# Will this change to a Trainium2 kernel pass its check?

The kernel runs 3 model parts in a row (swinl, fnetl, tinyllama) on the 8 cores of one Trainium2 chip. It is written with Tile and Bass and kept as a source tree under src/, which a build step joins into one file. The check builds it, runs it in the instruction-level simulator with the race detector on, and compares the outputs with a reference. The source before the change passes.

## The change

~~~diff
--- a/src/common/consts.py
+++ b/src/common/consts.py
@@ -6,6 +6,8 @@
     ("eighth", "x2", 16128, [128, 128], BF16),
     ("flip", "const", 768, [128, 32], BF16),
     ("ones", "const", 832, [1, 128], BF16),
+    ("pr_src", "const", 7520, [128, 2], F32),
+    ("pr_dst", "x2", 27488 - 256, [128, 16], F32),
     ("neg_half", "const", 1088, [128, 2], F32),
     ("tiny", "const", 1120, [128, 8], F32),
     ("mean8", "const", 6656, [128, 128], F32),
@@ -20,6 +22,7 @@
     g, t, pool = k.nc.gpsimd, k.t, k.pool
     k.at["tiny"] = pool.mark(g.memset(t["tiny"][:], 0.0))
     g.memset(t["neg_half"][:], -0.5)
+    k.at["pr_src"] = pool.mark(g.memset(t["pr_src"][:], 0.0))
     k.at["ones"] = pool.mark(g.memset(t["ones"][:], 1.0))
     pool.then(g.memset(t["ident"][:], 0.0))
     k.at["ident"] = pool.mark(diagonal(k, t["ident"][:], -1, 0))
--- a/src/common/exchange.py
+++ b/src/common/exchange.py
@@ -10,4 +10,8 @@
         k.at[name] = got, i.ins.remote_sem_inc()
         k.at[name + "_sent"] = sent, k.nc.gpsimd.remote_dma_broadcast_local_sem_inc
         k.sent.append(k.at[name + "_sent"])
+    def probe(self, i, *marks):
+        k = self.k
+        self.send(f"probe{i}", k.t["pr_dst"][:, 2 * i : 2 * i + 2], k.t["pr_src"][:16, :], k.at["pr_src"], *marks, repeat="R b f -> S (R b) f")
+        k.pool.wait(k.at[f"probe{i}_sent"])
 
--- a/src/common/stream.py
+++ b/src/common/stream.py
@@ -32,6 +32,7 @@
             k.sp.wait((self.ring[i], 16 * turn))
         k.nc.sync.dma_start(out=dst, in_=src).then_inc(self.ring[i], 16)
         self.begun.append((self.ring[i], 16 * (turn + 1)))
+        self.last = (self.ring[i], 16 * (turn + 1))
         if name:
             k.at[name], self.begun = self.begun, []
         return name
--- a/src/schedule.py
+++ b/src/schedule.py
@@ -62,6 +62,7 @@
     nc.gpsimd.remote_dma_hostgen_rebase()
     ln_in.transposed(k)
     consts.windows(k)
+    k.exchange.probe(0, k.at["w_v"])
     k.rank_pool = nc.gpsimd.partition_id()
 def second_loads(k):
     swinl_loads.block(k, k.rank_pool, k.at["s2"])
@@ -72,7 +73,9 @@
     k.exchange.send("x_got", k.t["x_got"][:], k.t["x_own"][:], k.at["x_own"], rearrange="R (S b) f -> S (R b) f")
     nc.scalar.preload_act_table(ACT.Gelu_apprx_tanh)
     fnetl_loads.channels(k, "sin_d", k.pool_side, k.rank_pool)
+    k.exchange.probe(1, k.at["sin_t"])
     k.stream.pieces(3, k.at["mix_got2_sent"], k.at["x_got_sent"])
+    w3 = k.stream.last
     consts.one_hot(k, 7)
     tables.spread(k, 2)
     consts.mean8(k, 3)
@@ -92,6 +95,7 @@
     ln_mid.transposed(k)
     ln_mid.send(k, "h2c")
     ln_mid.to_channels(k)
+    k.exchange.probe(2, w3)
     tables.transpose(k, (4, 5, 6))
     warm(k, 10, 7, hot(k, "w_v"))
     ln_mid.send(k, "h2de", k.at["h2cg"])
@@ -99,7 +103,9 @@
     k.pe.wait(k.at["w_up1"])
     warm(k, 8, 7, hot(k))
     mlp.up(k, "c", (4, 5, 6))
+    w2 = k.stream.last
     mlp.down_channels(k, (0, 1, 7))
+    k.exchange.probe(3, w2)
     fourier.begin(k)
     mlp.up(k, "d", (4, 5, 6))
     warm(k, 2, 0, hot(k))
@@ -123,9 +129,12 @@
     tokens.add(k, "yf", 2, 3, 6)
     tokens.first(k, 2, 3, 6, tokens.nothing, tokens.nothing, lambda: mlp.down(k, "d", 0, 0, 3, k.act))
     k.stream.pieces(3, k.at["yf2"])
+    w3 = k.stream.last
     tokens.send_transposed(k, "xT2", "x1hi", "xT2", 2, 3, 7, k.dve)
+    k.exchange.probe(4, w3)
     tokens.low_part(k, 2)
     k.stream.pieces(6, k.at["xT2_sent"])
+    w6 = k.stream.last
     tokens.begin_first(k, 0, 2, 2)
     gate_up.fold(k, 0)
     mlp.up(k, "e", (4, 5, 0))
@@ -134,6 +143,7 @@
     fnetl_mlp.down(k, 2, 2, 4, both)
     fnetl_mlp.send(k, 2)
     tokens.send_transposed(k, "xT01", "x1hi", "xT01", 0, 2, 7, k.dve)
+    k.exchange.probe(5, w6)
     mlp.down(k, "d", 0, 1, 3, k.act)
     for j, (batch, i) in enumerate((("d", 1), ("d", 2), ("e", 0), ("e", 1))):
         for n in range(2):
@@ -161,7 +171,9 @@
             fnetl_mlp.down_half(k, a, 0, n, (6, 2)[a] + n)
         fnetl_mlp.send(k, a, k.at["z"])
     mlp.finish(k, 6, k.at["y0c0"], k.at["y0c1"])
+    k.exchange.probe(6, k.at["w_up7"])
     mlp.send_rows(k)
+    k.exchange.probe(7, k.at["w_dn3_5"])
     gate_up.fold(k, 5, 6, 7)
     gate_up.matmuls(k, range(4))
     inputs.rows(k, 3)
~~~

## Review

The change adds eight probe broadcasts, two tiles pr_src and pr_dst, and a field last on the stream. The first question is how exchange.py builds send, its semaphores and its waits, since each probe passes through it.

~~~text
$ cat -n src/common/exchange.py | sed -n '1,40p'
1	class Exchange:
2	    def __init__(self, k):
3	        self.k, self.n = k, 0
4	    def send(self, name, dst, src, *after, **form):
5	        k, tc = self.k, self.k.tc
6	        got, sent = tc.alloc_semaphore(f"got_{self.n}", fresh=True), tc.alloc_semaphore(f"sent_{self.n}")
7	        self.n += 1
8	        k.pool.wait(*after)
9	        i = k.nc.gpsimd.remote_dma_broadcast_einops(dst, src, remote_sem=got, local_sem=sent, **form)
10	        k.at[name] = got, i.ins.remote_sem_inc()
11	        k.at[name + "_sent"] = sent, k.nc.gpsimd.remote_dma_broadcast_local_sem_inc
12	        k.sent.append(k.at[name + "_sent"])
~~~

exchange.py gives every send a got semaphore marked fresh and a sent semaphore, appended to k.sent. The stream gains a field last holding a ring semaphore and a count. The question here is how the ring is sized and whether a later turn on the same semaphore can blur the wait.

~~~text
$ cat -n src/common/stream.py | sed -n '1,70p'
1	RING = 4
2	HEAD = 10
3	PIECE = 4096
4	class Stream:
5	    def __init__(self, k):
6	        self.k, self.n, self.queue, self.begun = k, 0, [], []
7	        self.ring = [k.tc.alloc_semaphore(f"load_{i}") for i in range(RING + HEAD)]
8	    def add(self, loads):
9	        for name, dst, src in loads:
10	            rows = dst.shape[1] if len(dst.shape) == 3 else 1
11	            step = rows
12	            while step > 1 and 2 * step * dst.shape[-1] > PIECE:
13	                step = -(-step // 2)
14	            for lo in range(0, rows, step):
15	                hi = min(lo + step, rows)
16	                part = (dst, src) if rows == 1 else (dst[:, lo:hi, :], src[:, lo:hi, :])
17	                self.queue.append((name if hi == rows else None, *part))
18	    def until(self, last, *after):
19	        self.k.sp.wait(*after)
20	        while self.issue() != last:
21	            pass
22	    def pieces(self, n, *after):
23	        self.k.sp.wait(*after)
24	        for _ in range(n):
25	            self.issue()
26	    def issue(self):
27	        k = self.k
28	        name, dst, src = self.queue.pop(0)
29	        i, turn = (RING + self.n, 0) if self.n < HEAD else ((self.n - HEAD) % RING, (self.n - HEAD) // RING)
30	        self.n += 1
31	        if turn:
32	            k.sp.wait((self.ring[i], 16 * turn))
33	        k.nc.sync.dma_start(out=dst, in_=src).then_inc(self.ring[i], 16)
34	        self.begun.append((self.ring[i], 16 * (turn + 1)))
35	        if name:
36	            k.at[name], self.begun = self.begun, []
37	        return name
38	class Side:
39	    def __init__(self, k, lane, name):
40	        self.k, self.lane, self.name, self.n = k, lane, name, 0
41	    def load(self, parts, *after):
42	        sem = self.k.tc.alloc_semaphore(f"{self.name}_{self.n}")
43	        self.n += 1
44	        self.lane.wait(*after)
45	        for dst, src in parts:
46	            self.lane.e.dma_start(out=dst, in_=src).then_inc(sem, 16)
47	        return sem, 16 * len(parts)
~~~

The probes are placed in schedule.py. The question here is what stands before and after the first of them in program order.

~~~text
$ cat -n src/schedule.py | sed -n '1,80p'
1	from src import stores
2	from src.common import consts
3	from src.common.kernel import Kernel
4	from src.common.types import ACT
5	from src.common.warm import warm
6	from src.fnetl import fourier
7	from src.fnetl import loads as fnetl_loads
8	from src.fnetl import mlp as fnetl_mlp
9	from src.fnetl import plan as fnetl_plan
10	from src.fnetl import tables, tokens
11	from src.swinl import attention, ln_in, ln_mid
12	from src.swinl import loads as swinl_loads
13	from src.swinl import mix, mlp, oproj
14	from src.swinl import plan as swinl_plan
15	from src.tinyllama import down, gate_up, inputs
16	from src.tinyllama import loads as tiny_loads
17	from src.tinyllama import plan as tiny_plan
18	def run(tc, ins, outs):
19	    k = Kernel(tc, ins)
20	    k.put_dram(swinl_plan.DRAM + fnetl_plan.DRAM + tiny_plan.DRAM)
21	    for plan in (consts.PLAN, swinl_plan.PLAN, fnetl_plan.PLAN, tiny_plan.PLAN):
22	        k.put(plan)
23	    done = {}
24	    with tc.tile_critical(name="stack", done=done):
25	        start(k)
26	        swinl(k)
27	        fnetl(k)
28	        tinyllama(k)
29	        k.close(done, stores.arrivals(k))
30	    stores.run(k, outs)
31	def hot(k, name="w_up1"):
32	    return k.t[name][:].rearrange("p k c -> p (k c)")[:, :512]
33	def start(k):
34	    nc, t = k.nc, k.t
35	    for loads in (
36	        swinl_loads.stream(k),
37	        swinl_loads.stream_out(k),
38	        swinl_loads.stream_mlp(k),
39	        fnetl_loads.stream_tables(k),
40	        fnetl_loads.stream(k),
41	        tiny_loads.stream_gate_up(k),
42	        tiny_loads.stream_down(k),
43	    ):
44	        k.stream.add(loads)
45	    nc.scalar.preload_act_table(ACT.Exp)
46	    swinl_loads.small(k)
47	    k.stream.until("w_v")
48	    swinl_loads.tables(k, k.sp_side, 1, 2)
49	    k.stream.until("w_dn1")
50	    swinl_loads.small_late(k)
51	    fnetl_loads.small(k)
52	    tiny_loads.small(k)
53	    k.stream.until("sin_t")
54	    consts.first(k)
55	    k.pe.wait(k.at["ident"])
56	    warm(k, 46, 7, t["ident"], 128)
57	    ln_in.normalize(k)
58	    ln_in.columns(k)
59	    warm(k, 8, 7, t["ident"], 128)
60	    consts.reversal(k)
61	    k.at["v_ones"] = k.pool.mark(nc.gpsimd.memset(t["v"][:, :, :, 32:33], 1.0))
62	    nc.gpsimd.remote_dma_hostgen_rebase()
63	    ln_in.transposed(k)
64	    consts.windows(k)
65	    k.rank_pool = nc.gpsimd.partition_id()
66	def second_loads(k):
67	    swinl_loads.block(k, k.rank_pool, k.at["s2"])
68	    fnetl_loads.channels(k, "cos_d", k.pool_side, k.rank_pool)
69	def swinl(k):
70	    nc = k.nc
71	    attention.run(k, lambda: second_loads(k))
72	    k.exchange.send("x_got", k.t["x_got"][:], k.t["x_own"][:], k.at["x_own"], rearrange="R (S b) f -> S (R b) f")
73	    nc.scalar.preload_act_table(ACT.Gelu_apprx_tanh)
74	    fnetl_loads.channels(k, "sin_d", k.pool_side, k.rank_pool)
75	    k.stream.pieces(3, k.at["mix_got2_sent"], k.at["x_got_sent"])
76	    consts.one_hot(k, 7)
77	    tables.spread(k, 2)
78	    consts.mean8(k, 3)
79	    inputs.gain(k, 7)
80	    oproj.begin(k)
~~~

The diff places pr_src at const 7520 and pr_dst at x2 27232. The question here is which tiles of the plans lie in x2 or in const.

~~~text
$ grep -rnE '"(x2|const)"' src
src/swinl/plan.py:11:    ("colb", "const", 1152, [128, 48], BF16),
src/swinl/plan.py:12:    ("rows", "const", 1248, [6, 128], BF16),
src/swinl/plan.py:13:    ("cols", "const", 1504, [128, 60], F32),
src/swinl/plan.py:14:    ("b_o", "const", 1760, [1, 768], BF16),
src/swinl/plan.py:15:    ("b_dn1", "const", 3296, [1, 768], BF16),
src/swinl/plan.py:16:    ("st1", "const", 4832, [128, 2, 12], F32),
src/swinl/plan.py:17:    ("mv1", "const", 4928, [128, 2, 4], F32),
src/swinl/plan.py:18:    ("mx", "const", 4960, [128, 6, 4], F32),
src/swinl/plan.py:19:    ("rs", "const", 5056, [128, 3, 8], F32),
src/swinl/plan.py:20:    ("st2", "const", 5152, [128, 12], F32),
src/swinl/plan.py:21:    ("mv2", "const", 5216, [128, 4], F32),
src/swinl/plan.py:36:    ("x1", "x2", 0, [128, 768], F32),
src/swinl/plan.py:37:    ("xn2", "x2", 3072, [128, 768], BF16),
src/swinl/plan.py:38:    ("y0", "x2", 4608, [128, 768], BF16),
src/swinl/plan.py:39:    ("h2c", "x2", 6144, [128, 6, 48], BF16),
src/swinl/plan.py:40:    ("h2de", "x2", 6720, [128, 480], BF16),
src/swinl/plan.py:49:    ("hide", "x2", 21856, [128, 3, 2, 128], BF16),
src/common/arena.py:3:    "const": 7680,
src/common/arena.py:11:    "x2": 27488,
src/common/consts.py:3:    ("ident", "const", 0, [128, 128], BF16),
src/common/consts.py:4:    ("wsel", "const", 256, [128, 256], BF16),
src/common/consts.py:5:    ("wsel12", "x2", 16384, [96, 180], BF16),
src/common/consts.py:6:    ("eighth", "x2", 16128, [128, 128], BF16),
src/common/consts.py:7:    ("flip", "const", 768, [128, 32], BF16),
src/common/consts.py:8:    ("ones", "const", 832, [1, 128], BF16),
src/common/consts.py:9:    ("neg_half", "const", 1088, [128, 2], F32),
src/common/consts.py:10:    ("tiny", "const", 1120, [128, 8], F32),
src/common/consts.py:11:    ("mean8", "const", 6656, [128, 128], F32),
src/common/consts.py:12:    ("dev8", "const", 5600, [128, 128], F32),
src/common/consts.py:13:    ("mod16", "x2", 16896, [16, 128], BF16),
src/common/consts.py:14:    ("mod12", "x2", 17152, [12, 96], BF16),
src/common/consts.py:15:    ("blk8", "x2", 17408, [8, 128], BF16),
src/tinyllama/plan.py:6:    ("g_rows", "const", 7168, [16, 128], BF16),
src/tinyllama/plan.py:7:    ("g_col", "const", 7424, [128, 16], F32),
src/tinyllama/plan.py:8:    ("ms", "const", 7488, [128, 8], F32),
src/tinyllama/plan.py:16:    ("part3", "x2", 23392, [128, 2048], BF16),
src/tinyllama/plan.py:19:    ("red3", "x2", 17760, [96, 2048], BF16),
src/fnetl/plan.py:7:    ("rows2", "x2", 14848, [8, 5, 128], BF16),
src/fnetl/plan.py:10:    ("gains", "x2", 13824, [128, 4, 128], BF16),
src/fnetl/plan.py:11:    ("b_up2b", "const", 5280, [128, 4], BF16),
(42 lines in all)
~~~

The first 80 lines of schedule.py show the places of probes 0 and 1. The question here is what stands around probes 2 to 5.

~~~text
$ cat -n src/schedule.py | sed -n '80,159p'
80	    oproj.begin(k)
81	    warm(k, 10, 6, hot(k, "w_v"))
82	    mix.transpose(k, 0, 4)
83	    ln_in.more_columns(k)
84	    mix.transpose(k, 1, 5)
85	    oproj.add(k, 0)
86	    mix.transpose(k, 2, 3)
87	    oproj.add(k, 1)
88	    oproj.residual(k)
89	    oproj.add(k, 2)
90	    warm(k, 4, 7, hot(k, "w_v"))
91	    ln_mid.normalize(k)
92	    ln_mid.transposed(k)
93	    ln_mid.send(k, "h2c")
94	    ln_mid.to_channels(k)
95	    tables.transpose(k, (4, 5, 6))
96	    warm(k, 10, 7, hot(k, "w_v"))
97	    ln_mid.send(k, "h2de", k.at["h2cg"])
98	    k.stream.pieces(2, k.at["h2cg"], k.at["x1_1"], *(k.at[f"mix_got{m}_sent"] for m in range(3)))
99	    k.pe.wait(k.at["w_up1"])
100	    warm(k, 8, 7, hot(k))
101	    mlp.up(k, "c", (4, 5, 6))
102	    mlp.down_channels(k, (0, 1, 7))
103	    fourier.begin(k)
104	    mlp.up(k, "d", (4, 5, 6))
105	    warm(k, 2, 0, hot(k))
106	def fnetl(k):
107	    t, both = k.t, (k.dve, k.act)
108	    k.stream.pieces(2, k.at["redc2_sent"])
109	    for i in range(3):
110	        fourier.add(k, i)
111	    warm(k, 2, 0, hot(k))
112	    fourier.send_rows(k)
113	    fourier.positions(k, 2, 1, 7, k.act)
114	    warm(k, 2, 0, hot(k))
115	    fourier.channels(k, 2, 0, both)
116	    fourier.send(k, 2)
117	    fourier.positions(k, 0, 2, 2, k.dve)
118	    warm(k, 5, 7, hot(k))
119	    tokens.begin_first(k, 2, 3, 6)
120	    for a in range(2):
121	        fourier.channels(k, a, (4, 0)[a], both)
122	        fourier.send(k, a)
123	    tokens.add(k, "yf", 2, 3, 6)
124	    tokens.first(k, 2, 3, 6, tokens.nothing, tokens.nothing, lambda: mlp.down(k, "d", 0, 0, 3, k.act))
125	    k.stream.pieces(3, k.at["yf2"])
126	    tokens.send_transposed(k, "xT2", "x1hi", "xT2", 2, 3, 7, k.dve)
127	    tokens.low_part(k, 2)
128	    k.stream.pieces(6, k.at["xT2_sent"])
129	    tokens.begin_first(k, 0, 2, 2)
130	    gate_up.fold(k, 0)
131	    mlp.up(k, "e", (4, 5, 0))
132	    tokens.add(k, "yf", 0, 2, 2)
133	    tokens.first(k, 0, 2, 2, lambda: fnetl_mlp.up(k, "xT2", (4, 5, 0, 1)), tokens.nothing, tokens.nothing)
134	    fnetl_mlp.down(k, 2, 2, 4, both)
135	    fnetl_mlp.send(k, 2)
136	    tokens.send_transposed(k, "xT01", "x1hi", "xT01", 0, 2, 7, k.dve)
137	    mlp.down(k, "d", 0, 1, 3, k.act)
138	    for j, (batch, i) in enumerate((("d", 1), ("d", 2), ("e", 0), ("e", 1))):
139	        for n in range(2):
140	            mlp.down(k, batch, i, n, (0, 1, 4, 5)[(2 * j + n) % 4], (k.act, k.dve)[n])
141	    for a in range(2):
142	        tokens.low_part(k, a)
143	    tokens.begin_second(k, 2, 3, 6)
144	    mlp.send_parts(k, k.at["red2_2"])
145	    tokens.add(k, "red2_", 2, 3, 6)
146	    tokens.second_statistics(k, 2, 3, 6, tokens.nothing, lambda: mlp.critical_rows(k, 0, 0), lambda: mlp.critical_rows(k, 1, 1))
147	    tokens.second(k, 2, 3, 6)
148	    warm(k, 2, 7, hot(k))
149	    tokens.send_transposed(k, "z", "y1o", "xT2", 2, 3, 7, k.dve)
150	    k.stream.pieces(1, k.at["red5_sent"])
151	    k.stream.until("w_dn3_5", k.at["z_sent"])
152	    inputs.squares(k)
153	    inputs.scale(k, 6)
154	    gate_up.fold(k, 1, 2)
155	    fnetl_mlp.up(k, "xT01", (2, 3, 0, 1))
156	def tinyllama(k):
157	    inputs.sort(k)
158	    gate_up.fold(k, 3, 4)
159	    for a in range(2):
~~~

The question here is what follows the last probes up to the end of schedule.py.

~~~text
$ cat -n src/schedule.py | sed -n '160,220p'
160	        for n in range(2):
161	            fnetl_mlp.down_half(k, a, 0, n, (6, 2)[a] + n)
162	        fnetl_mlp.send(k, a, k.at["z"])
163	    mlp.finish(k, 6, k.at["y0c0"], k.at["y0c1"])
164	    mlp.send_rows(k)
165	    gate_up.fold(k, 5, 6, 7)
166	    gate_up.matmuls(k, range(4))
167	    inputs.rows(k, 3)
168	    gate_up.matmuls(k, (4, 5))
169	    gate_up.matmuls(k, (6, 7), (0,))
170	    gate_up.silu(k, 0)
171	    gate_up.matmuls(k, (6, 7), (1,))
172	    gate_up.silu(k, 1)
173	    down.residual(k, (0, 1))
174	    tokens.begin_second(k, 0, 2, 3)
175	    gate_up.transpose(k, 0, 2)
176	    down.residual(k, (2, 3))
177	    down.matmuls(k, range(3))
178	    gate_up.transpose(k, 1, 4)
179	    tokens.add(k, "red2_", 0, 2, 3)
180	    tokens.second_statistics(k, 0, 2, 3, lambda: down.matmuls(k, (3,)), lambda: down.matmuls(k, (4,)), lambda: down.matmuls(k, (5,)))
181	    tokens.second(k, 0, 2, 3)
182	    for a in range(2):
183	        tokens.send_rows(k, a)
184	    k.rank = k.nc.sync.partition_id()
185	    down.sums(k)
~~~

part3 at x2 23392 with 4096 bytes per row reaches 27488, so it covers pr_dst at 27232 to 27296; pr_src at const 7520 starts where ms ends. The question here is how the zones sit in SBUF.

~~~text
$ cat -n src/common/arena.py | sed -n '1,80p'
1	from src.common.types import F32
2	ZONES = {
3	    "const": 7680,
4	    "w_in": 24576,
5	    "w_o": 9216,
6	    "w_mlp1": 9216,
7	    "w_dft": 32768,
8	    "w_mlp2": 16384,
9	    "w_l3": 69632,
10	    "out": 13312,
11	    "x2": 27488,
12	}
13	class Arena:
14	    def __init__(self, nc):
15	        self.nc, at, self.base = nc, 0, {}
16	        total = sum(ZONES.values())
17	        self.slab = nc.alloc_sbuf_tensor("arena_slab", [128, total // 4], F32)
18	        start = nc.sbuf_base - total
19	        for zone, size in ZONES.items():
20	            self.base[zone] = start + at
21	            at += size
22	        self.psum = nc.alloc_psum_tensor("arena_psum", [128, 8 * 512], F32)
23	        self.span = {}
24	    def put(self, name, zone, offset, shape, dtype):
25	        size = 4 if dtype == F32 else 2
26	        for n in shape[1:]:
27	            size *= n
28	        assert offset % 32 == 0 and offset + size <= ZONES[zone], (name, offset, size)
29	        t = self.nc.alloc_sbuf_tensor_at(name, list(shape), dtype, offset=self.base[zone] + offset)
30	        self.span[name] = self.base[zone] + offset, self.base[zone] + offset + size
31	        return t
32	    def aliases(self, name):
33	        lo, hi = self.span[name]
34	        return [n for n, (a, b) in self.span.items() if n != name and a < hi and lo < b]
35	    def bank(self, b, n=1, dtype=F32):
36	        ap = self.psum[:, b * 512 : (b + n) * 512]
37	        return ap if dtype == F32 else ap.bitcast(dtype)
~~~

The overlap of part3 with pr_dst is a data race hazard. The question here is where part3 is written, read or rearranged.

~~~text
$ grep -rnE 'part3|part\{|"part|red3' src
src/swinl/mlp.py:34:    done = copy(k, lane, t["part5"][:, g, c], out)
src/swinl/mlp.py:36:    k.at.setdefault(f"part5_{g}", []).append(done)
src/swinl/mlp.py:55:        done.append(copy(k, lane, t["partc"][:, j, :], k.arena.bank(b)[:, :384]))
src/swinl/mlp.py:58:            dst, src = (t[name][:, j - 1 : j + 1, :].rearrange("p k r -> p (k r)") for name in ("redc", "partc"))
src/swinl/mlp.py:61:    k.exchange.send("red5", k.t["red5"][:], k.t["part5"][:], *(k.at[f"part5_{g}"] for g in range(5)), *after, rearrange="R (S b) g c -> S (R b) g c")
src/swinl/plan.py:43:    ("partc", "w_l3", 51968, [128, 6, 384], BF16),
src/swinl/plan.py:48:    ("part5", "w_in", 9984, [128, 5, 768], BF16),
src/tinyllama/down.py:23:    done = copy(k, lane, t["part3"][:, c], k.arena.bank(BANKS[n]))
src/tinyllama/down.py:25:    k.exchange.send(f"red3_{n}", t["red3"][:, c], t["part3"][32:, c], done, rearrange="R (S b) f -> S (R b) f")
src/tinyllama/down.py:31:        k.pe.wait(k.at[f"red3_{n // 2}"])
src/tinyllama/down.py:32:        inst = nc.tensor.matmul(y, lhsT=t["wsel12"][:, 84 - 12 * n : 180 - 12 * n], rhs=t["red3"][:, 256 * n : 256 * n + 256], start=n == 0, stop=n == 7)
src/tinyllama/plan.py:16:    ("part3", "x2", 23392, [128, 2048], BF16),
src/tinyllama/plan.py:19:    ("red3", "x2", 17760, [96, 2048], BF16),
src/fnetl/mlp.py:33:        done.append(copy(k, lane, t["part2"][:, a, 512 * n : 512 * n + 512], k.arena.bank(b0 + n)))
src/fnetl/mlp.py:35:    k.at[f"part2_{a}"] = done
src/fnetl/mlp.py:44:    done = copy(k, k.act, t["part2"][:, a, c], k.arena.bank(bank))
src/fnetl/mlp.py:46:    k.at.setdefault(f"part2_{a}", []).append(done)
src/fnetl/mlp.py:49:    k.exchange.send(f"red2_{a}", t["red2"][:, a, :], t["part2"][:, a, :], k.at[f"part2_{a}"], *after, rearrange="R (S b) f -> S (R b) f")
src/fnetl/plan.py:17:    ("part2", "w_o", 0, [128, 3, 1024], BF16),
src/fnetl/fourier.py:60:        done.append(copy(k, lane, t["part2"][:, a, 512 * n : 512 * n + 512], k.arena.bank(b0 + n)))
src/fnetl/fourier.py:62:    k.at[f"yf_part{a}"] = done
src/fnetl/fourier.py:65:    k.exchange.send(f"yf{a}", t["red2"][:, a, :], t["part2"][:, a, :], k.at[f"yf_part{a}"], *after, rearrange="R (S b) f -> S (R b) f")
~~~

The arena asserts only zone bounds and multiples of 32, so overlap is silent; down.py lines 23 to 25 write and send part3. The question here is what orders those writes and which columns each takes.

~~~text
$ cat -n src/tinyllama/down.py | sed -n '1,50p'
1	from src.common.lanes import copy
2	from src.tinyllama.config import HID_TILES
3	BANKS = (6, 7, 0, 1)
4	SUM = 4
5	def residual(k, chunks):
6	    t = k.t
7	    k.take(*(BANKS[n] for n in chunks))
8	    k.pe.wait(k.at["z_rows"], k.at["eighth"])
9	    for n in chunks:
10	        k.nc.tensor.matmul(k.arena.bank(BANKS[n]), lhsT=t["eighth"][:], rhs=t["z_rows"][:, 512 * (n % 2) : 512 * (n % 2) + 512], start=True, stop=False)
11	def matmuls(k, tiles):
12	    nc, t = k.nc, k.t
13	    for m in tiles:
14	        k.pe.wait(k.at[f"hidT3_{m // 3}"], k.at[f"w_dn3_{m}"])
15	        w = 64 if m == HID_TILES - 1 else 128
16	        for n, b in enumerate(BANKS):
17	            inst = nc.tensor.matmul(k.arena.bank(b), lhsT=t["hidT3"][:w, m, :], rhs=t["w_dn3"][:w, m, 512 * n : 512 * n + 512], start=False, stop=m == HID_TILES - 1)
18	            if m == HID_TILES - 1:
19	                send(k, n, k.pe.mark(inst))
20	def send(k, n, ready):
21	    t, lane, c = k.t, (k.dve, k.act)[n % 2], slice(512 * n, 512 * n + 512)
22	    lane.wait(ready)
23	    done = copy(k, lane, t["part3"][:, c], k.arena.bank(BANKS[n]))
24	    k.give([done], BANKS[n])
25	    k.exchange.send(f"red3_{n}", t["red3"][:, c], t["part3"][32:, c], done, rearrange="R (S b) f -> S (R b) f")
26	def sums(k):
27	    nc, t = k.nc, k.t
28	    k.take(SUM)
29	    y = k.arena.bank(SUM)[:96, :256]
30	    for n in range(8):
31	        k.pe.wait(k.at[f"red3_{n // 2}"])
32	        inst = nc.tensor.matmul(y, lhsT=t["wsel12"][:, 84 - 12 * n : 180 - 12 * n], rhs=t["red3"][:, 256 * n : 256 * n + 256], start=n == 0, stop=n == 7)
33	    k.dve.wait(k.pe.mark(inst))
34	    done = copy(k, k.dve, t["y2"][:], y)
35	    k.give([done], SUM)
36	    k.exchange.send("y2g", k.dram["y2g"][:, :].rearrange("t (n c) -> t n c", n=8), t["y2"][:], done, repeat="R (n b) f -> S (R b) n f", sizes={"n": 8})
~~~

inputs.rows comes after probe 7 in program order. The question here is whether it holds a send and what orders the later work behind it.

~~~text
$ cat -n src/tinyllama/inputs.py | sed -n '1,70p'
1	from src.common import norm
2	from src.common.types import ACT, BF16, OP
3	from src.tinyllama.config import EPS
4	def gain(k, bank):
5	    nc, t = k.nc, k.t
6	    k.take(bank)
7	    k.pe.wait(k.at["g_rows"], k.at["ident"])
8	    pt = k.arena.bank(bank, dtype=BF16)[:, :16]
9	    k.dve.wait(k.pe.mark(nc.tensor.transpose(pt, t["g_rows"][:], t["ident"][:16, :16])))
10	    k.at["g_col"] = k.dve.mark(nc.vector.tensor_copy(t["g_col"][:], pt))
11	    k.give([k.at["g_col"]], bank)
12	def sort(k):
13	    nc, t = k.nc, k.t
14	    k.dve.wait(k.at["z"], k.at["v_red2_2"])
15	    for h in range(8):
16	        src = t["xT2"][:, :, 16 * h : 16 * h + 16]
17	        k.at[f"zT{h}"] = k.dve.mark(nc.vector.tensor_copy(t["zT"][:, h, :].rearrange("p (r b) -> p r b", b=16), src))
18	def rows(k, bank):
19	    nc, t = k.nc, k.t
20	    k.take(bank)
21	    k.pe.wait(k.at["zT7"])
22	    out = k.arena.bank(bank, dtype=BF16)
23	    for h in range(8):
24	        inst = nc.tensor.transpose(out[:, 128 * h : 128 * h + 128], t["zT"][:, h, :], t["ident"][:])
25	    k.act.wait(k.pe.mark(inst))
26	    k.at["z_rows"] = k.act.mark(nc.scalar.copy(t["z_rows"][:], out))
27	    k.give([k.at["z_rows"]], bank)
28	def squares(k):
29	    k.act.wait(k.at["y1o2"])
30	    k.at["squares"] = k.act.mark(k.nc.scalar.activation(k.t["square"][:], k.t["y1o"][:, 2, :], ACT.Square, accum_out=k.t["ms"][:, 0:1]))
31	def scale(k, bank):
32	    nc, t = k.nc, k.t
33	    ms, own = t["ms"], t["rms_own"]
34	    k.take(bank)
35	    k.pe.wait(k.at["squares"])
36	    out = k.arena.bank(bank)[:, :1]
37	    m = k.pe.mark(nc.tensor.matmul(out, lhsT=t["mean8"][:], rhs=ms[:, 0:1], start=True, stop=True))
38	    k.dve.wait(m)
39	    m = k.dve.mark(nc.vector.tensor_scalar(out=ms[:, 1:2], in0=out, scalar1=1.0 / 128, scalar2=EPS, op0=OP.mult, op1=OP.add))
40	    k.give([m], bank)
41	    r = norm.rsqrt(k, ms[:, 2:3], ms[:, 1:2], m)
42	    k.dve.wait(r)
43	    k.dve.then(nc.vector.tensor_scalar_mul(own[:, 0:1], ms[:, 2:3], 0.5))
44	    m = k.dve.mark(nc.vector.tensor_tensor(out=own[:, 1:2], in0=ms[:, 2:3], in1=own[:, 0:1], op=OP.mult))
45	    k.exchange.send("rms", t["rms"][:], own[:16, :], m, repeat="R b f -> S (R b) f")
~~~

rms is sent at schedule.py line 153, before probe 7, so it orders nothing after it. The silu and matmul steps stand between probe 7 and the part3 copies. The question here is whether they wait for rms or for any other arrival sent after probe 7.

~~~text
$ cat -n src/tinyllama/gate_up.py | sed -n '1,80p'
1	from src.common.types import ACT, BF16, OP
2	from src.tinyllama.config import CHUNKS
3	BANKS = ((0, 1), (4, 5))
4	def fold(k, *tiles):
5	    nc, w, g = k.nc, k.t["w_gu"], k.t["g_col"]
6	    for kt in tiles:
7	        lo, hi, ready = w[:, :, kt, :], w[:, :, 8 + kt, :], (k.at[f"w_gate{kt}"], k.at[f"w_up{kt}"], k.at["g_col"])
8	        k.act.wait(*ready)
9	        scaled = k.act.mark(nc.scalar.activation(hi, hi, ACT.Identity, scale=g[:, 8 + kt : 9 + kt]))
10	        k.dve.wait(*ready)
11	        k.dve.wait(k.dve.mark(nc.vector.tensor_scalar_mul(lo, lo, g[:, kt : kt + 1])), scaled)
12	        k.at[f"w_gu{kt}"] = k.dve.mark(nc.vector.tensor_tensor(out=lo, in0=lo, in1=hi, op=OP.add))
13	def matmuls(k, tiles, chunks=(0, 1)):
14	    nc, t = k.nc, k.t
15	    for c in chunks:
16	        if tiles[0] == 0:
17	            k.take(*BANKS[c])
18	    for kt in tiles:
19	        k.pe.wait(k.at[f"zT{kt}"], k.at[f"w_gu{kt}"])
20	        for c in chunks:
21	            lo, hi = CHUNKS[c]
22	            for i, b in enumerate(BANKS[c]):
23	                inst = nc.tensor.matmul(k.arena.bank(b)[:, : hi - lo], lhsT=t["zT"][:, kt, :], rhs=t["w_gu"][:, i, kt, lo:hi], start=kt == 0, stop=kt == 7)
24	            if kt == 7:
25	                k.at[f"gu{c}"] = k.pe.mark(inst)
26	def silu(k, c):
27	    nc, t = k.nc, k.t
28	    lo, hi = CHUNKS[c]
29	    g, u = (k.arena.bank(b)[:, : hi - lo] for b in BANKS[c])
30	    th, gated = t["th"][:, lo:hi], t["gated"][:, lo:hi]
31	    k.act.wait(k.at[f"gu{c}"], k.at["rms"])
32	    k.dve.wait(k.act.mark(nc.scalar.activation(th, g, ACT.Tanh, scale=t["rms"][:, 0:1])), k.at["rms"])
33	    k.dve.then(nc.vector.scalar_tensor_tensor(out=gated, in0=th, scalar=1.0, in1=g, op0=OP.add, op1=OP.mult))
34	    k.at[f"hid3_{c}"] = k.dve.mark(nc.vector.scalar_tensor_tensor(out=t["hid3"][:, lo:hi], in0=u, scalar=t["rms"][:, 1:2], in1=gated, op0=OP.mult, op1=OP.mult))
35	    k.give([k.at[f"hid3_{c}"]], *BANKS[c])
36	def transpose(k, c, b):
37	    nc, t = k.nc, k.t
38	    lo, hi = CHUNKS[c]
39	    k.take(b)
40	    k.pe.wait(k.at[f"hid3_{c}"])
41	    pt = k.arena.bank(b, dtype=BF16)[:, :384].rearrange("p (k c) -> p k c", c=128)
42	    for j in range(3):
43	        at = lo + 128 * j
44	        w = min(128, hi - at)
45	        inst = nc.tensor.transpose(pt[:w, j, :], t["hid3"][:, at : at + w], t["ident"][:])
46	    k.act.wait(k.pe.mark(inst))
47	    if c == 0:
48	        done = k.act.mark(nc.scalar.copy(t["hidT3"][:, :3, :], pt))
49	    else:
50	        nc.scalar.copy(t["hidT3"][:, 3:5, :], pt[:, :2, :])
51	        done = k.act.mark(nc.scalar.copy(t["hidT3"][:64, 5, :], pt[:64, 2, :]))
52	    k.at[f"hidT3_{c}"] = done
53	    k.give([done], b)
~~~

The copies to part3 depend on tokens.add and second_statistics. The question here is which arrivals those steps wait for.

~~~text
$ cat -n src/fnetl/tokens.py | sed -n '1,80p'
1	from src.common import norm
2	from src.common.lanes import copy
3	from src.common.types import BF16, OP
4	from src.fnetl.config import EPS
5	def window(k, h):
6	    return k.t["wsel"][:, 128 - 16 * h : 256 - 16 * h]
7	def columns(k, lo, hi, bank):
8	    n, ap = hi - lo, k.arena.bank(bank)
9	    return ap[:, : 128 * n], ap[:, 128 * n : 130 * n], ap[:, 130 * n : 131 * n]
10	def begin_first(k, lo, hi, bank):
11	    nc, t = k.nc, k.t
12	    k.take(bank)
13	    k.pe.wait(k.at["xrow"], k.at["consts"])
14	    x = t["xrow"][:, lo:hi].rearrange("b a r (j c) -> b j a r c", c=16)
15	    for h in range(8):
16	        nc.tensor.matmul(columns(k, lo, hi, bank)[0], lhsT=window(k, h)[:16], rhs=x[:, h], start=h == 0, stop=False, skip_group_check=True)
17	def begin_second(k, lo, hi, bank):
18	    nc, t = k.nc, k.t
19	    k.take(bank)
20	    k.pe.wait(k.at["rows2"], *(k.at[f"{name}{a}"] for name in ("x1hi", "x1lo") for a in range(lo, hi)))
21	    v = columns(k, lo, hi, bank)[0]
22	    nc.tensor.matmul(v, lhsT=t["blk8"][:], rhs=t["rows2"][:, 4, :].unsqueeze(1).to_broadcast([8, hi - lo, 128]), start=True, stop=False, skip_group_check=True)
23	    for name in ("x1hi", "x1lo"):
24	        nc.tensor.matmul(v, lhsT=t["ident"][:], rhs=t[name][:, lo:hi, :], start=False, stop=False, skip_group_check=True)
25	def add(k, name, lo, hi, bank):
26	    nc, t = k.nc, k.t
27	    k.pe.wait(*(k.at[f"{name}{a}"] for a in range(lo, hi)))
28	    for h in range(8):
29	        inst = nc.tensor.matmul(columns(k, lo, hi, bank)[0], lhsT=window(k, h), rhs=t["red2"][:, lo:hi, 128 * h : 128 * h + 128], start=False, stop=h == 7, skip_group_check=True)
30	    k.at[f"v_{name}{lo}"] = k.pe.mark(inst)
31	def nothing():
32	    pass
33	def statistics(k, name, lo, hi, bank, meanwhile):
34	    nc, t, n = k.nc, k.t, hi - lo
35	    tiles, token, deviation = columns(k, lo, hi, bank)
36	    mv = t["mv3"][:, lo:hi, :]
37	    k.dve.wait(k.at[f"v_{name}{lo}"], k.at["gains"])
38	    for i in range(n):
39	        m = k.dve.mark(nc.vector.bn_stats(out=t["st3"][:, lo + i, :], in_=tiles[:, 128 * i : 128 * i + 128]))
40	    k.dve.wait(m)
41	    for i in range(n):
42	        m = k.dve.mark(nc.vector.bn_aggr(out=mv[:, i, 0:2], in_=t["st3"][:, lo + i, :]))
43	    meanwhile[0]()
44	    k.dve.wait(m)
45	    plus_eps = k.dve.mark(nc.vector.tensor_scalar_add(mv[:, :, 1], mv[:, :, 1], EPS))
46	    k.pe.wait(m, k.at["mean8"])
47	    m = k.pe.mark(nc.tensor.matmul(deviation, lhsT=t["dev8"][:], rhs=mv[:, :, 0], start=False, stop=True, skip_group_check=True))
48	    k.dve.wait(m, plus_eps)
49	    for i in range(n):
50	        d = deviation[:, i : i + 1]
51	        m = k.dve.mark(nc.vector.scalar_tensor_tensor(out=mv[:, i, 1:2], in0=d, scalar=d, in1=mv[:, i, 1:2], op0=OP.mult, op1=OP.add))
52	    meanwhile[1]()
53	    k.pe.wait(m)
54	    m = k.pe.mark(nc.tensor.matmul(token, lhsT=t["mean8"][:], rhs=mv[:, :, 0:2], start=False, stop=True, skip_group_check=True))
55	    k.dve.wait(m)
56	    m = k.at[f"mean_{name}{lo}"] = k.dve.mark(nc.vector.tensor_copy(mv[:, :, 2:4], token.rearrange("p (a c) -> p a c", c=2)))
57	    k.at[f"rstd_{name}{lo}"] = norm.rsqrt(k, mv[:, :, 5], mv[:, :, 3], m)
58	    meanwhile[2]()
59	def normalize(k, name, lo, hi, bank, i, out):
60	    nc, t = k.nc, k.t
61	    tiles = columns(k, lo, hi, bank)[0].rearrange("p (a c) -> p a c", c=128)
62	    k.dve.wait(k.at[f"mean_{name}{lo}"])
63	    for a in range(lo, hi):
64	        m = k.dve.mark(nc.vector.scalar_tensor_tensor(out=t["t1"][:, a, :], in0=tiles[:, a - lo], scalar=t["mv3"][:, a, 2:3], in1=t["gains"][:, i, :], op0=OP.subtract, op1=OP.mult))
65	    k.give([m], bank)
66	    k.dve.wait(m, k.at[f"rstd_{name}{lo}"])
67	    for a in range(lo, hi):
68	        k.at[f"{out}{a}"] = k.dve.mark(nc.vector.scalar_tensor_tensor(out=t[out][:, a, :], in0=t["t1"][:, a, :], scalar=t["mv3"][:, a, 5:6], in1=t["gains"][:, i + 1, :], op0=OP.mult, op1=OP.add))
69	def first(k, lo, hi, bank, *meanwhile):
70	    statistics(k, "yf", lo, hi, bank, meanwhile or (nothing,) * 3)
71	    normalize(k, "yf", lo, hi, bank, 0, "x1hi")
72	def second_statistics(k, lo, hi, bank, *meanwhile):
73	    statistics(k, "red2_", lo, hi, bank, meanwhile or (nothing,) * 3)
74	def second(k, lo, hi, bank):
75	    normalize(k, "red2_", lo, hi, bank, 2, "y1o")
76	def low_part(k, a):
77	    nc, t = k.nc, k.t
78	    m = k.dve.mark(nc.vector.scalar_tensor_tensor(out=t["x1f"][:, a, :], in0=t["t1"][:, a, :], scalar=t["mv3"][:, a, 5:6], in1=t["gains"][:, 1, :], op0=OP.mult, op1=OP.add))
79	    k.dve.wait(m, k.at[f"x1hi{a}"])
80	    k.at[f"x1lo{a}"] = k.dve.mark(nc.vector.tensor_tensor(out=t["x1lo"][:, a, :], in0=t["x1f"][:, a, :], in1=t["x1hi"][:, a, :], op=OP.subtract))
~~~

The run is to show whether the check reports a race between a probe arrival and part3.

## Verdict

1. The change adds eight broadcasts, each awaited only at its sender, into pr_dst at x2 27232 to 27296.
2. SBUF: pr_src at const 7520 starts where ms ends (7488 + 32). part3 spans x2 23392 to 27488, so pr_dst covers its columns 1920 to 1951; arena.py line 28 checks bounds and alignment only.
3. down.py line 23 writes those columns for n=3 on ACT. Before, part3 was alone there.
4. Probes 0 to 5 precede the red2_0 and red2_1 sends (schedule.py line 162), whose arrivals PE awaits in tokens.add before down.matmuls of tile 5.
5. Probes 6 and 7 follow those sends, and rms is sent earlier, at line 153. The next broadcast, red3, is awaited in down.sums, after the copy. A slow core's probe 6 or 7 can land during or after this core's copy, with nothing between. This weighs most and should come out as a data race.
6. Stream waits: ring turns wait for the previous turn (stream.py line 32), so counts are unambiguous. The pieces awaited depend on sends issued earlier in program order, so a deadlock is unlikely.

Forecast: data race.

## The check

~~~text
tile_stack_swinl_fnetl_tinyllama.py: 37 modules, 1571 lines
E   concourse.bass_interp.WorkerRaceCondition: Worker process crashed during simulation: 1 (exit code 1), 3 (exit code 1), 5 (exit code 1), 8 (exit code 1)
E   Worker 1 raised bass_rust.RaceCondition: Multi-core race on timed_kernel/part3_195: prior op issued by core 0, current op issued by core 0 (detected on core 0)
E   WRITE(timed_kernel/part3_195) without proper synchronization with prior op WRITE(timed_kernel/pr_dst_101) that updates got_0 to 2, but this WRITE only waited on got_0 >= 0.
E   Prior Instruction I-397 :  PL RemoteDMABroadcastHostgenTriggerAnt wait:S[load_11]>=16 out=[dt.float32@timed_kernel/pr_dst_101_set:[[16, 128], [1, 2]]] in=[dt.float32@timed_kernel/pr_src_100_set:[[2, 16], [1, 2]]] contiguous_bytes=8 remote_sem=126 remote_sem_name=got_0 local_sem_update=SyncUpdate(sync_type='semaphore', id=127, ant_name='sent_0', update_mode='sem-add-imm', update_value=16, update_reg=None) src_stride_d=0 src_stride_i=262144 src_stride_j=0 dst_stride_s=4194304 dst_stride_i=262144 dst_stride_j=0 dim_i=16 dim_j=1 dst_shared=False cce=0 cce_dtype=0 replica_group_size=8 port_peer_only=False  layer=timed_kernel
E   Current Instruction I-3673 : ACT TensorCopy wait:S[pe_lane]>=129 out=[dt.bfloat16@timed_kernel/part3_195_set+1536:[[2048, 128], [1, 512]]] in=[dt.float32@arena_psum_set+512:[[4096, 128], [1, 512]]]  update:S[act_lane]++1 layer=timed_kernel
E   Prior WRITE AP: PhysicalAccessPattern(ap=[[16, 16], [1, 2]], offset=0, dtype=dt.float32, dynamic_ap_info=None, memref='timed_kernel/pr_dst_101', memsetref='timed_kernel/pr_dst_101_set', shape_register=None, bass_ap=None)
E   Current WRITE AP: PhysicalAccessPattern(ap=[[2048, 128], [1, 512]], offset=1536, dtype=dt.bfloat16, dynamic_ap_info=None, memref='timed_kernel/part3_195', memsetref='timed_kernel/part3_195_set', shape_register=None, bass_ap=None)
E   Shadow view of prior WRITE:62
E   Shadow view of current WRITE:1578
E   Prior Instruction Traceback:
E     File "test_sim_stack_swinl_fnetl_tinyllama.py", line 1161, in test_tile_stack_swinl_fnetl_tinyllama
E       _rtest()
E     File "test_sim_stack_swinl_fnetl_tinyllama.py", line 867, in test_tile_stack_swinl_fnetl_tinyllama
E       _ret = tile_stack_swinl_fnetl_tinyllama_kernel(tc, ins, outs)
E     File "src/main.py:6, in tile_stack_swinl_fnetl_tinyllama_kernel
E       schedule__run(tc, ins, outs)
E     File "src/schedule.py:25, in schedule__run
E       schedule__start(k)
E     File "src/schedule.py:65, in schedule__start
E       k.exchange.probe(0, k.at["w_v"])
E     File "src/common/exchange.py:15, in probe
E       self.send(f"probe{i}", k.t["pr_dst"][:, 2 * i : 2 * i + 2], k.t["pr_src"][:16, :], k.at["pr_src"], *marks, repeat="R b f -> S (R b) f")
E     File "src/common/exchange.py:9, in send
E       i = k.nc.gpsimd.remote_dma_broadcast_einops(dst, src, remote_sem=got, local_sem=sent, **form)
E     File "concourse/bass.py", line 830, in remote_dma_broadcast_einops
E   Current Instruction Traceback:
E     File "test_sim_stack_swinl_fnetl_tinyllama.py", line 1161, in test_tile_stack_swinl_fnetl_tinyllama
E       _rtest()
E     File "test_sim_stack_swinl_fnetl_tinyllama.py", line 867, in test_tile_stack_swinl_fnetl_tinyllama
E       _ret = tile_stack_swinl_fnetl_tinyllama_kernel(tc, ins, outs)
E     File "src/main.py:6, in tile_stack_swinl_fnetl_tinyllama_kernel
E       schedule__run(tc, ins, outs)
E     File "src/schedule.py:28, in schedule__run
E       schedule__tinyllama(k)
E     File "src/schedule.py:192, in schedule__tinyllama
E       fnetl_tokens__second_statistics(k, 0, 2, 3, lambda: tinyllama_down__matmuls(k, (3,)), lambda: tinyllama_down__matmuls(k, (4,)), lambda: tinyllama_down__matmuls(k, (5,)))
E     File "src/fnetl/tokens.py:73, in fnetl_tokens__second_statistics
E       fnetl_tokens__statistics(k, "red2_", lo, hi, bank, meanwhile or (fnetl_tokens__nothing,) * 3)
E     File "src/fnetl/tokens.py:58, in fnetl_tokens__statistics
...
E     File "src/common/lanes.py:22, in common_lanes__copy
E       return lane.mark(k.nc.scalar.copy(dst, src) if lane is k.act else k.nc.vector.tensor_copy(dst, src))
E   caused by RuntimeError: in instruction I-3673: OpDebugInfo(OpDebugInfoData { op_name: None, tensorizer_id: None, filename: Some("tile_stack_swinl_fnetl_tinyllama.py"), lineno: Some(84), bass_funcname: Some("common_lanes__copy"), kernel_name: Some("test_tile_stack_swinl_fnetl_tinyllama:timed_kernel"), 
E   (The other workers' errors are in this exception's `raised`, and on stderr.)
1 failed
~~~

## Finding the cause

The run answered the open point: the ACT copy to part3 conflicts with probe 0 on core 0, since nothing waits for got_0. The question here is whether any line of the changed tree waits for a probe arrival or uses pr_dst elsewhere.

~~~text
$ grep -rnE 'probe|pr_dst|pr_src' src
src/schedule.py:65:    k.exchange.probe(0, k.at["w_v"])
src/schedule.py:76:    k.exchange.probe(1, k.at["sin_t"])
src/schedule.py:98:    k.exchange.probe(2, w3)
src/schedule.py:108:    k.exchange.probe(3, w2)
src/schedule.py:134:    k.exchange.probe(4, w3)
src/schedule.py:146:    k.exchange.probe(5, w6)
src/schedule.py:174:    k.exchange.probe(6, k.at["w_up7"])
src/schedule.py:176:    k.exchange.probe(7, k.at["w_dn3_5"])
src/common/consts.py:9:    ("pr_src", "const", 7520, [128, 2], F32),
src/common/consts.py:10:    ("pr_dst", "x2", 27488 - 256, [128, 16], F32),
src/common/consts.py:25:    k.at["pr_src"] = pool.mark(g.memset(t["pr_src"][:], 0.0))
src/common/exchange.py:13:    def probe(self, i, *marks):
src/common/exchange.py:15:        self.send(f"probe{i}", k.t["pr_dst"][:, 2 * i : 2 * i + 2], k.t["pr_src"][:16, :], k.at["pr_src"], *marks, repeat="R b f -> S (R b) f")
src/common/exchange.py:16:        k.pool.wait(k.at[f"probe{i}_sent"])
~~~

A moved pr_dst leaves the arrivals on the probe semaphores unawaited when the context closes. The question here is how the library treats a clear of a semaphore with an unordered increment.

~~~text
$ grep -rnE 'SemaphoreRace|unwaited|never waited|not waited|cleared (before|while)|[Cc]lear.*race' lib/concourse
(library or docs, not printed)
~~~

The close step in kernel.py waits for the sent semaphores. The question here is which lines of stores.py list arrivals and what they name.

~~~text
$ grep -rnE . src/stores.py
1:ARRIVALS = {
2:    "y0g": ("y0g", "y0g_own"),
3:    "z_rows": ("z_rows",),
4:    "y1g": ("y1g0", "y1g1"),
5:    "y2g": ("y2g",),
6:}
7:def arrivals(k):
8:    return {name: [k.at[m] for m in marks] for name, marks in ARRIVALS.items()}
9:def run(k, outs):
10:    t, (y0, y1, y2) = k.t, outs
11:    k.nc.sync.dma_start(out=y1[256:, :], in_=t["z_rows"][:], cond=k.rank == 0)
12:    k.nc.sync.dma_start(out=y0[:, :], in_=k.dram["y0g"][:, :768], cond=k.rank == 0)
13:    k.nc.sync.dma_start(out=y1[:256, :], in_=k.dram["y1g"][:, :], cond=k.rank == 0)
14:    k.nc.sync.dma_start(out=y2[:, :], in_=k.dram["y2g"][:, :], cond=k.rank == 0)
~~~

The free range in const must be exact before a move. The question here is the complete list of const tiles.

~~~text
$ grep -rnE '"const"' src
src/swinl/plan.py:11:    ("colb", "const", 1152, [128, 48], BF16),
src/swinl/plan.py:12:    ("rows", "const", 1248, [6, 128], BF16),
src/swinl/plan.py:13:    ("cols", "const", 1504, [128, 60], F32),
src/swinl/plan.py:14:    ("b_o", "const", 1760, [1, 768], BF16),
src/swinl/plan.py:15:    ("b_dn1", "const", 3296, [1, 768], BF16),
src/swinl/plan.py:16:    ("st1", "const", 4832, [128, 2, 12], F32),
src/swinl/plan.py:17:    ("mv1", "const", 4928, [128, 2, 4], F32),
src/swinl/plan.py:18:    ("mx", "const", 4960, [128, 6, 4], F32),
src/swinl/plan.py:19:    ("rs", "const", 5056, [128, 3, 8], F32),
src/swinl/plan.py:20:    ("st2", "const", 5152, [128, 12], F32),
src/swinl/plan.py:21:    ("mv2", "const", 5216, [128, 4], F32),
src/common/arena.py:3:    "const": 7680,
src/common/consts.py:3:    ("ident", "const", 0, [128, 128], BF16),
src/common/consts.py:4:    ("wsel", "const", 256, [128, 256], BF16),
src/common/consts.py:7:    ("flip", "const", 768, [128, 32], BF16),
src/common/consts.py:8:    ("ones", "const", 832, [1, 128], BF16),
src/common/consts.py:9:    ("pr_src", "const", 7520, [128, 2], F32),
src/common/consts.py:11:    ("neg_half", "const", 1088, [128, 2], F32),
src/common/consts.py:12:    ("tiny", "const", 1120, [128, 8], F32),
src/common/consts.py:13:    ("mean8", "const", 6656, [128, 128], F32),
src/common/consts.py:14:    ("dev8", "const", 5600, [128, 128], F32),
src/tinyllama/plan.py:6:    ("g_rows", "const", 7168, [16, 128], BF16),
src/tinyllama/plan.py:7:    ("g_col", "const", 7424, [128, 16], F32),
src/tinyllama/plan.py:8:    ("ms", "const", 7488, [128, 8], F32),
src/fnetl/plan.py:11:    ("b_up2b", "const", 5280, [128, 4], BF16),
src/fnetl/plan.py:12:    ("b_up2", "const", 5312, [128, 4], F32),
~~~

The complete const list ends with ms at 7488 to 7520 and pr_src at 7520 to 7528, in a zone of 7680 bytes, so 7552 to 7616 is free. stores.py lists the y2g arrival for the buffer that the y2 store reads, and each core sends y2g after its probes. The question for this run is whether pr_dst there removes the race and the check passes.

The race detector names I-3673, the ACT copy of down.py line 23 into part3 columns 1536 to 2047, against I-397, the broadcast of probe 0 from schedule.py line 65 into pr_dst. src/common/consts.py line 10 of the change places pr_dst at x2 27488 - 256 = 27232, with 16 x 4 = 64 bytes per partition, while part3 covers x2 23392 to 27488. The broadcast raises got_0 to 2, and the copy has waited for got_0 >= 0. The arrival of a probe is thus not ordered before the copy. The shared bytes belong to part3 columns that down.py line 25 sends from row 32 on, while no line reads pr_dst; const 7552 to 7616 is held by no other tile and stays inside the zone of 7680.

~~~diff
--- a/src/common/consts.py
+++ b/src/common/consts.py
@@ -7,7 +7,7 @@
     ("flip", "const", 768, [128, 32], BF16),
     ("ones", "const", 832, [1, 128], BF16),
     ("pr_src", "const", 7520, [128, 2], F32),
-    ("pr_dst", "x2", 27488 - 256, [128, 16], F32),
+    ("pr_dst", "const", 7552, [128, 16], F32),
     ("neg_half", "const", 1088, [128, 2], F32),
     ("tiny", "const", 1120, [128, 8], F32),
     ("mean8", "const", 6656, [128, 128], F32),
~~~

The race between pr_dst and part3 likely disappears, since no tile shares the new bytes. The probes and their waits stay. The kernel likely passes; what remains uncertain is whether the close of the context accepts got semaphores of the probes for which no wait exists.

~~~text
tile_stack_swinl_fnetl_tinyllama.py: 37 modules, 1571 lines
E   concourse.bass_interp.WorkerRaceCondition: Worker process crashed during simulation: 1 (exit code 1), 3 (exit code 1), 4 (exit code 1), 5 (exit code 1), 6 (exit code 1), 8 (exit code 1)
E   Worker 1 raised bass_rust.SemaphoreRace: Pool (I-3936) clears semaphore 126:got_0 from 16 to 0 but is not ordered after these increments of it, which may then land after it:
E     core 0 (I-397) (incremented it to 2)
E     core 2 (I-397) (incremented it to 4)
E     core 6 (I-397) (incremented it to 6)
E     core 1 (I-397) (incremented it to 8)
E     core 7 (I-397) (incremented it to 10)
E     core 5 (I-397) (incremented it to 12)
E     core 4 (I-397) (incremented it to 14)
E     core 3 (I-397) (incremented it to 16)
E   (The other workers' errors are in this exception's `raised`, and on stderr.)
1 failed
~~~

The run showed that the open point fired: the Pool clear of got_0 at the close is unordered after the eight increments to 16. The question for this run is whether a Pool wait for each probe's arrival in the close list orders that clear.

The message names I-3936, a Pool clear of got_0 from 16 to 0, with the eight increments of I-397, one from each core and each raising the count by 2, unordered before it. By the docstring of alloc_semaphore (tile_rust.pyi lines 735 to 737), closing the context clears such a semaphore and frees its id, unless a call of free_semaphores in a critical section has done so before. The probe in exchange.py lines 13 to 16 waits for its own sent semaphore and not for the arrivals, and the grep for probe over src showed no wait for an arrival. kernel.py lines 29 and 30 make Pool wait for every pair in k.sent ahead of the memset that ends the stack. The pair of got and its count, k.at of the probe's name, is missing from that list, and the same holds for all eight probes that the change added.

~~~diff
--- a/src/common/exchange.py
+++ b/src/common/exchange.py
@@ -14,4 +14,5 @@
         k = self.k
         self.send(f"probe{i}", k.t["pr_dst"][:, 2 * i : 2 * i + 2], k.t["pr_src"][:16, :], k.at["pr_src"], *marks, repeat="R b f -> S (R b) f")
         k.pool.wait(k.at[f"probe{i}_sent"])
+        k.sent.append(k.at[f"probe{i}"])
 
~~~

Pool waits at the close for the count of 16 on each of the eight probe semaphores, before the memset in kernel.py line 31. The clear is then likely ordered after the increments, and no core should block, since each sends its probes without waiting for arrivals of probes. The check likely passes.

~~~text
tile_stack_swinl_fnetl_tinyllama.py: 37 modules, 1572 lines
Relative error of output 0 in the simulator: 4.289e-03
Relative error of output 1 in the simulator: 5.456e-03
Relative error of output 2 in the simulator: 6.962e-03
1 passed
~~~

The fix was run again with one part left out at a time (lines of the changed kernel):
- src/common/consts.py:10: needed; without it: E   concourse.bass_interp.WorkerRaceCondition: Worker process crashed during simulation: 5 (exit code 1), 6 (exit code 1), 7 (exit code 1)
- src/common/exchange.py:17: needed; without it: E   concourse.bass_interp.WorkerRaceCondition: Worker process crashed during simulation: 1 (exit code 1), 3 (exit code 1), 4 (exit code 1), 5 (exit code 1), 6 (exit code 1), 7 (exit code 1)

## Why

The change placed pr_dst at x2 27232 to 27296, inside part3 at x2 23392 to 27488. Each probe waits for its sent semaphore, and no line waited for its got semaphore. The first run reported a RaceCondition on core 0: the ACT copy into part3 against probe 0's write of pr_dst, with got_0 waited only to 0.

The first try moved pr_dst to const 7552 and expected a likely pass with the got counts still unawaited. Its run reported a SemaphoreRace: Pool's clear of got_0 was not ordered after eight increments, one from each core. With the probes' got pairs in k.sent as well, the check passed; without either part it failed.

In these runs, a got semaphore that no engine awaited left Pool's clear unordered after its increments, while Pool waits for the full got counts held.

Read before the verdict: src/common/exchange.py:1-40, src/common/stream.py:1-70, src/schedule.py:1-80, src/schedule.py:80-159, src/schedule.py:160-220, src/common/arena.py:1-80, src/tinyllama/down.py:1-50, src/tinyllama/inputs.py:1-70, src/tinyllama/gate_up.py:1-80, src/fnetl/tokens.py:1-80.
